# Will this change to a Trainium2 kernel pass its check?

The kernel runs 3 model parts in a row (tinyllama, hgrn, minicpm2) on the 8 cores of one Trainium2 chip. It is written with Tile and Bass and kept as a source tree under src/, which a build step joins into one file. The check builds it, runs it in the instruction-level simulator with the race detector on, and compares the outputs with a reference. The source before the change passes.

## The change

~~~diff
--- a/src/common/arena.py
+++ b/src/common/arena.py
@@ -1,8 +1,8 @@
 import random
 from src.common.timeline import STAGE
 LIMIT = 207 * 1024
-ALIGN = 64
-TRIES = 400
+ALIGN = 32
+TRIES = 2000
 def solve(buffers):
     rows = []
     for name, size, first, last, *slots in buffers:
--- a/src/common/consts.py
+++ b/src/common/consts.py
@@ -6,6 +6,7 @@
     ("ident32", 512, FIRST, LAST),
     ("ones32", 512, FIRST, LAST),
     ("ones", 2, FIRST, LAST),
+    ("warm", 1024, FIRST, LAST),
     ("turn", 256, FIRST, "attn"),
     ("mask", 256, FIRST, "attn"),
     ("landing", 8192, "up2", LAST, 2),
@@ -18,7 +19,7 @@
     ("side", 384, "upA", "proj3", 3),
     ("lift", 384, "upA", "proj3", 2),
     ("sq", 768, "proj", "tail", 2),
-    ("y_own", 1024, "upB", LAST, 2),
+    ("y_own", 1024, "up2", LAST, 2),
 ]
 def _diagonal(nc, t, value, base, columns):
     nc.gpsimd.affine_select(out=t, in_=t, compare_op=ALU.not_equal, fill=value, base=base, pattern=[[-1, columns]], channel_multiplier=1)
@@ -26,6 +27,8 @@
     t = cx.tile(name, [128, 128], dtype)
     cx.nc.gpsimd.memset(t[:], 0.0)
     _diagonal(cx.nc, t[:], 1.0, 0, 128)
+def warm(cx):
+    cx.nc.vector.memset(cx.tile("warm", [128, 512], BF16)[:], 0.0)
 def build(cx):
     nc = cx.nc
     nc.vector.memset(cx.tile("ones32", [128, 128], F32)[:], 1.0)
--- a/src/common/ctx.py
+++ b/src/common/ctx.py
@@ -9,9 +9,10 @@
         self.live, self.turns = {}, {}
         self.pid = self.nc.sync.partition_id()
     def tile(self, name, shape, dtype, chunk=""):
-        offset, step, slots = self.places[name]
-        turn = self.turns.get(name, 0)
-        self.turns[name] = turn + 1
+        place = name + chunk if name + chunk in self.places else name
+        offset, step, slots = self.places[place]
+        turn = self.turns.get(place, 0)
+        self.turns[place] = turn + 1
         size = 2 if dtype == BF16 else 4
         for n in shape[1:]:
             size *= n
--- a/src/common/matmul.py
+++ b/src/common/matmul.py
@@ -1,3 +1,4 @@
+from src.common.ctx import F32
 def accumulate(cx, targets, ktiles, first=True, last=True):
     n, m = len(ktiles), len(targets)
     for i, (k, rhs) in enumerate(ktiles):
@@ -5,4 +6,9 @@
             start, stop = first and i == j == 0, last and i == n - 1 and j == m - 1
             done = cx.nc.tensor.matmul(ps, lhsT=weights(k), rhs=rhs, start=start, stop=stop)
     return done
+def keep_warm(cx, columns, bank):
+    ps = cx.bank([128, 512], F32, (bank,))
+    for at in range(0, columns, 512):
+        n = min(512, columns - at)
+        cx.nc.tensor.matmul(ps[:, :n], lhsT=cx["ident"][:], rhs=cx["warm"][:, :n], start=True, stop=True)
 
--- a/src/common/stream.py
+++ b/src/common/stream.py
@@ -6,7 +6,7 @@
         self.name, self.first, self.last, self.pieces = name, first, last, pieces
     def buffers(self):
         out = []
-        for i, (shape, _) in enumerate(self.pieces):
+        for i, (shape, *_) in enumerate(self.pieces):
             size = 2
             for n in shape[1:]:
                 size *= n
@@ -21,15 +21,17 @@
     def feed(self, *names, count=None):
         for name in names:
             todo = self.loads[name].pieces[len(self.arrived[name]) :]
-            for shape, fill in todo[:count]:
-                self._start(name, shape, fill)
+            for shape, fill, *prepare in todo[:count]:
+                self._start(name, shape, fill, *prepare)
     def hold(self, instruction):
         self.gate = instruction
-    def _start(self, name, shape, fill):
+    def _start(self, name, shape, fill, prepare=None):
         cx, semaphore = self.cx, self.ring[self.turn % RING]
         self.turn += 1
         tile = cx.tile(f"{name}.{len(self.arrived[name])}", shape, BF16)
         parts = fill(cx.ins, tile)
+        if prepare is not None:
+            prepare(cx.nc, tile)
         with cx.tc.tile_critical(name="load", done={(semaphore, 16 * len(parts)): [tile]}):
             section = cx.tc.active_crit_inst
             for dst, src in parts:
--- a/src/hgrn/gates.py
+++ b/src/hgrn/gates.py
@@ -12,7 +12,7 @@
     scale = norm.gathered_row(cx, cx["sums_ally0g" + chunk.name][:OWNERS], chunk.groups, D, "row3", (7,), chunk.name)
     for (name, at), bank in zip(COLUMNS.items(), banks):
         ps[name] = cx.bank([128, n], F32, (bank,))
-        matmul.accumulate(cx, [(ps[name][:], lambda k: cx.stream.ktile("wg2", k)[:, at : at + 128])], ktiles)
+        last = matmul.accumulate(cx, [(ps[name][:], lambda k: cx.stream.ktile("wg2", k)[:, at : at + 128])], ktiles)
         if name == "f0":
             next(scale)
         if name == "f1u1":
@@ -20,7 +20,7 @@
             row = cx["row3" + chunk.name]
             keeps.append(_keep_and_feed(cx, 0, ps["f0"][:], ps["u0"][:], row))
             keeps.append(_keep_and_feed(cx, 1, ps[name][0:64], ps[name][64:128], row))
-        yield
+        yield last
     sides = [cx.tile("side2", [rows, n], BF16) for rows in (128, 64)]
     glu.silu_scaled(cx, ps["y0"][:], row[:], sides[0][:])
     glu.silu_scaled(cx, ps["y1"][64:128], row[64:128], sides[1][:])
--- a/src/hgrn/plan.py
+++ b/src/hgrn/plan.py
@@ -24,7 +24,7 @@
     Load("wg2", "upA", "gatesB", by_ktiles(KT, 640, 4, lambda ins: [(0, ins["hgrn_w_f"]), (256, ins["hgrn_w_u"]), (448, ins["hgrn_w_y"])])),
     Load("wp2", "upA", "proj2B", rows_192("hgrn_w_o_own")),
     Load("wgu2", "gatesA", "proj3", by_ktiles(KT, 1024, 3, lambda ins: [(0, ins["hgrn_w_mgate"]), (512, ins["hgrn_w_mup"])])),
-    Load("wd2", "gatesA", "proj3", by_ktiles(4, 1536, 2, lambda ins: [(0, ins["hgrn_w_mdown"])])),
+    Load("wd2", "upA", "proj3", by_ktiles(4, 1536, 2, lambda ins: [(0, ins["hgrn_w_mdown"])])),
 ]
 def join_ends(cx):
     for t in cx.stream.arrived["wg2"]:
--- a/src/hgrn/project.py
+++ b/src/hgrn/project.py
@@ -8,9 +8,9 @@
     for m in range(2):
         nc.tensor.matmul(ps[:, m], lhsT=cx["bias_o"][:, m * 128 : m * 128 + 128], rhs=cx["ones_row"][:, :n], start=False, stop=False)
     targets = [(ps[:, m], lambda k, m=m: cx.stream.ktile("wp2", k)[:, m * 128 : m * 128 + 128]) for m in range(2)]
-    matmul.accumulate(cx, targets, ktiles(cx["z_full" + chunk.name], cx["z_half" + chunk.name]), first=False)
+    last = matmul.accumulate(cx, targets, ktiles(cx["z_full" + chunk.name], cx["z_half" + chunk.name]), first=False)
     send(cx, chunk, ps, "hgrn_g_m", "xg2", "xn2")
-    yield
+    yield last
     residual.send_sums(cx, chunk, "xg2")
     yield
 def ktiles(full, half):
--- a/src/minicpm2/plan.py
+++ b/src/minicpm2/plan.py
@@ -4,10 +4,10 @@
 from src.minicpm2.config import BLOCKS, KT, PAIRS, SEQS
 BUFFERS = [
     ("kT3", PAIRS * 642 * 2, "mid", "scores"),
-    ("h3", KT * 24 * 2, "qkv3", "qkv3"), ("flat3", 1280, "qkv3", "qkv3"), ("angles3", 128, "in", "qkv3"),
-    ("rot3", 1024, "qkv3", "qkv3", 3), ("turned3", 512, "qkv3", "qkv3"), ("new_v", 128, "in", "mix"),
-    ("qz", 1880, "in", "scores"), ("own3", 48, "in", "mix"), ("spread3", 48, "mix", "mix"),
-    ("p3", 1284, "scores", "mix"), ("pT3", 720, "mix", "mix"), ("p_new", 144, "in", "mix"),
+    ("h3", KT * 24 * 2, "qkv3", "qkv3"), ("flat3", 1280, "qkv3", "qkv3"), ("angles3", 128, "up2", "qkv3"),
+    ("rot3", 1024, "qkv3", "qkv3", 3), ("turned3", 512, "qkv3", "qkv3"), ("new_v", 128, "up2", "mix"),
+    ("qz", 1880, "up2", "scores"), ("own3", 48, "up2", "mix"), ("spread3", 48, "mix", "mix"),
+    ("p3", 1284, "scores", "mix"), ("pT3", 720, "mix", "mix"), ("p_new", 144, "up2", "mix"),
     ("m4", 768, "mix", "mix"), ("mA", 48, "mix", "fin3"), ("mB", 48, "mix", "fin3"),
     ("m_full", 384, "tail", "proj3"), ("m_half", 432, "tail", "proj3"),
     ("xn3", 192, "proj3", "proj3"), ("sq3", 96, "proj3", "proj3"), ("x4", 100, "proj3", "fin3"), ("x4_all", 832, "qkv3", "fin3"),
@@ -27,11 +27,11 @@
     return [(t[:], ins["minicpm2_w_down"].rearrange("(k p) n -> p k n", p=120))]
 LOADS = [
     Load("k_past", "upA", "proj2B", _past("minicpm2_k_past")),
-    Load("wq3", "tail", "qkv3", by_ktiles(KT, 320, 12, lambda ins: [(at, ins["minicpm2_w_" + x]) for at, x in ((0, "q"), (192, "k"), (256, "v"))])),
-    Load("v_past", "tail", "mix", _past("minicpm2_v_past")),
-    Load("wp3", "qkv3", "proj3", rows_192("minicpm2_w_o_own")),
+    Load("wq3", "up2", "qkv3", by_ktiles(KT, 320, 12, lambda ins: [(at, ins["minicpm2_w_" + x]) for at, x in ((0, "q"), (192, "k"), (256, "v"))])),
+    Load("v_past", "gatesB", "mix", _past("minicpm2_v_past")),
+    Load("wp3", "upA", "proj3", rows_192("minicpm2_w_o_own")),
     Load("wgu3", "qkv3", "up3", by_ktiles(KT, 960, 3, lambda ins: [(0, ins["minicpm2_w_gate"]), (480, ins["minicpm2_w_up"])])),
-    Load("wd3", "qkv3", "up3", [([120, 4, 1536], _down)]),
+    Load("wd3", "mix", "up3", [([120, 4, 1536], _down)]),
 ]
 EXCHANGES = {
     "m": ("m", "T", [("m_full", "", [128, 8, SEQS], BF16), ("m_half", "", [128, 9, SEQS], BF16)]),
--- a/src/schedule.py
+++ b/src/schedule.py
@@ -1,5 +1,5 @@
 from concourse import bass, mybir
-from src.common import arena, consts, vectors
+from src.common import arena, consts, matmul, vectors
 from src.common.chunks import A, B, BODY, TAIL
 from src.common.ctx import BF16, F32, Ctx
 from src.common.exchange import Exchange
@@ -27,11 +27,11 @@
         cx.stream = Stream(cx, LOADS)
         with tc.manual_schedule(engines=ORDERED):
             start(cx)
-            tinyllama(cx)
-            hgrn(cx)
+            hgrn(cx, tinyllama(cx))
             minicpm2(cx)
             cx.exchange.finish()
 def start(cx):
+    consts.warm(cx)
     consts.identity(cx, "ident", BF16)
     consts.identity(cx, "ident32", F32)
     inputs.load(cx)
@@ -48,9 +48,7 @@
     go(project1.run(cx, A, 0), project1.run(cx, B, 1))
     up, scale = mlp1.up_by_rows(cx, A), mlp1.row(cx, A)
     cx.stream.hold(some(up, 1))
-    cx.stream.feed("wd1", "wg2", "wp2", "k_past")
-    p1.pad_down(cx)
-    qkv3.prepare(cx)
+    cx.stream.feed("wd1", "wg2", "wp2", "k_past", "wd2", "wp3")
     some(up, 6)
     some(scale, 1)
     some(up, 3)
@@ -59,21 +57,26 @@
     scale, down = mlp1.row(cx, B), mlp1.down(cx, A, ANY)
     some(scale, 1)
     go(up)
-    some(down, 1)
-    go(scale, down)
-def hgrn(cx):
-    up, summed = mlp1.up(cx, B), finish1.reduce(cx, A, 6)
-    some(up, 3)
+    up = mlp1.up(cx, B, early=True)
+    some(up, 1)
+    go(scale)
+    some(up, 1)
+    go(down)
+    return up
+def hgrn(cx, up):
+    summed = finish1.reduce(cx, A, 6)
+    some(up, 2)
     some(summed, 1)
     some(up, 1)
     go(summed)
     go(up)
-    cx.stream.feed("wgu2", "wd2")
+    cx.stream.feed("wgu2", count=3)
     p2.join_ends(cx)
     go(gates.run(cx, A, (0, 1, 2, 3, 4)), scan.run(cx, A))
     down, projected = mlp1.down(cx, B, ANY), project2.run(cx, A, 6)
     some(down, 6)
-    some(projected, 1)
+    cx.stream.hold(some(projected, 1))
+    cx.stream.feed("wgu2")
     some(down, 1)
     go(projected, down)
     turning = cache.turn(cx, lambda: cx.spare)
@@ -82,21 +85,24 @@
     summed, up, scale = finish1.reduce(cx, B, 6), mlp2.up(cx, A, A, (0, 1, 4, 5), early=True), mlp2.row(cx, A)
     some(summed, 1)
     some(scale, 1)
-    cx.stream.hold(some(up, 1))
+    some(up, 1)
     go(summed, scale)
     some(up, 1)
-    go(gates.run(cx, B, (0, 1, 2, 3, 4)))
-    go(scan.run(cx, B))
+    gated = gates.run(cx, B, (0, 1, 2, 3, 4))
+    cx.stream.hold(some(gated, 1))
+    cx.stream.feed("v_past")
+    go(gated, scan.run(cx, B))
     consts.landings(cx)
+    qkv3.prepare(cx)
     go(up, mlp2.down(cx, A, ANY))
     projected = project2.run(cx, B, 6)
-    some(projected, 1)
+    cx.stream.hold(some(projected, 1))
+    cx.stream.feed("wq3")
     cx.spare = (2, 3)
     some(turning, 3)
     go(projected, turning)
     tail, scale = mlp2.up(cx, TAIL, B, ANY, early=True), mlp2.row(cx, B)
-    cx.stream.hold(some(tail, 1))
-    cx.stream.feed("wq3", "v_past")
+    some(tail, 1)
     go(scale, finish1.store(cx, A, 6), tail, mlp2.down(cx, TAIL, ANY), finish1.store(cx, B, 5))
 def minicpm2(cx):
     body = (unit for stage in (mlp2.up(cx, BODY, B, (0, 1, 2)), mlp2.down(cx, BODY, (0, 1, 2))) for unit in stage)
@@ -106,16 +112,21 @@
     some(body, 1)
     asking = qkv3.run(cx)
     cx.stream.hold(some(asking, 1))
-    cx.stream.feed("wp3", "wgu3", "wd3")
+    cx.stream.feed("wgu3")
     some(body, 1)
     go(asking)
-    for step, units in ((scores.run(cx), (1, 0)), (mix.run(cx), (0, 0))):
-        for count in units:
-            some(step, 1)
-            some(body, count)
-        go(step)
+    scored = scores.run(cx)
+    some(scored, 1)
+    some(body, 1)
+    go(scored)
+    cx.stream.feed("wd3")
+    go(mix.run(cx))
     go(body, finish2.store(cx, A, 2))
     go(project3.run(cx))
-    go(finish2.reduce(cx, BODY, B, 2), finish2.store(cx, B, 0))
-    go(mlp3.up(cx), mlp3.down(cx), finish3.run(cx))
+    matmul.keep_warm(cx, 8192, 3)
+    go(finish2.reduce(cx, BODY, B, 2))
+    matmul.keep_warm(cx, 6144, 3)
+    up = mlp3.up(cx)
+    some(up, 1)
+    go(finish2.store(cx, B, 0), up, mlp3.down(cx), finish3.run(cx))
 
--- a/src/tinyllama/attention.py
+++ b/src/tinyllama/attention.py
@@ -1,4 +1,4 @@
-from src.common import softmax, transpose
+from src.common import matmul, softmax, transpose
 from src.common.ctx import BF16, F32
 from src.common.exchange import ROWS
 from src.tinyllama import qkv
@@ -14,6 +14,7 @@
             if n == 0:
                 qkv.tile(cx, 0)
             p[n] = _weights(cx, t, head)
+            matmul.keep_warm(cx, 512 if t < 2 else 256, 7)
             if head == 1 and t + 1 < TT:
                 qkv.tile(cx, t + 1)
         if 0 <= n - LAG_NORM < len(items):
--- a/src/tinyllama/mlp.py
+++ b/src/tinyllama/mlp.py
@@ -32,7 +32,7 @@
         yield last
     for i in range(6):
         _gated(cx, i, banks[i], cx["row2" + chunk.name], hid)
-def up(cx, chunk):
+def up(cx, chunk, early=False):
     x, n = cx["xg1_all" + chunk.name], chunk.n
     hid = _hidden(cx, chunk)
     ktiles = [(k, x[:, k // 2, (k % 2) * n : (k % 2) * n + n]) for k in range(KT)]
@@ -40,6 +40,8 @@
         ps = cx.bank([128, 2, n], F32, (6, 0, 1, 2, 3, 4, 5))
         for side, at in _tiles(i):
             matmul.accumulate(cx, [(ps[:, side], lambda k, at=at: cx.stream.ktile(W, k)[:, at : at + 128])], ktiles)
+        if early and i == 0:
+            yield
         _gated(cx, i, ps, cx["row2" + chunk.name], hid)
         yield
 def down(cx, chunk, ring):
--- a/src/tinyllama/plan.py
+++ b/src/tinyllama/plan.py
@@ -10,8 +10,8 @@
     ("qT", 1536, "qkv", "attn"), ("kT", 768, "qkv", "attn"), ("v", 384, "qkv", "attn"),
     ("p", 768, "attn", "attn", 5), ("pT", 768, "attn", "attn", 6),
     ("mixT", 768, "attn", "upA", 2), ("mix_all", 6144, "in", "proj", 2),
-    ("xn1", 1536, "proj", "mid", 2), ("xg1", 768, "proj", "upB", 2), ("xg1_all", 6144, "attn", "upB", 2),
-    ("row2", 768, "upA", "upB", 2), ("hid1", 2304, "upA", "downB", 2),
+    ("xn1", 1536, "proj", "mid", 2), ("xg1", 768, "proj", "upB", 2), ("xg1_allA", 6144, "attn", "upA"), ("xg1_allB", 6144, "attn", "upB"),
+    ("row2", 768, "upA", "upB", 2), ("hid1A", 2304, "upA", "upB"), ("hid1B", 2304, "upA", "downB"),
     ("part1", 6144, "upA", "gatesB"), ("recv1", 6144, "proj", "mid"),
     ("y0", 768, "upB", "tail", 2), ("y0g", 768, "upB", "up2", 2), ("y0g_all", 6144, "upA", "gatesB"),
 ]
@@ -25,19 +25,19 @@
     return [(t[:, i], ins["tinyllama_w_" + x].rearrange("(p kt) n -> p kt n", kt=KT)) for i, x in enumerate("kv")]
 def _down_last(ins, t):
     return [(t[0:64, 0], ins["tinyllama_w_down"][640:704])]
+def _pad(nc, t):
+    nc.vector.memset(t[64:128, 0], 0.0)
 _down = by_ktiles(5, 2048, 2, lambda ins: [(0, ins["tinyllama_w_down"][0:640])])
 LOADS = [
     Load("wkv_raw", "in", "qkv", [([128, 2, KT, 64], _kv_piece)]),
     Load("wq", "in", "qkv", [([128, 4, 256], _p_major("tinyllama_w_q", 4)(k)) for k in range(0, KT, 4)]),
     Load("wo1", "in", "proj", by_ktiles(KT, 256, 8, lambda ins: [(0, ins["tinyllama_w_o"])])),
     Load("wgu1", "in", "upB", by_ktiles(KT, 2 * HIDDEN + 64, 2, lambda ins: [(0, ins["tinyllama_w_gate"]), (HIDDEN + 64, ins["tinyllama_w_up"])])),
-    Load("wd1", "attn", "downB", _down + [([128, 1, 2048], _down_last)]),
+    Load("wd1", "upA", "downB", _down + [([128, 1, 2048], _down_last, _pad)]),
 ]
 def join_ends(cx, piece):
     t = cx.stream.arrived["wgu1"][piece]
     cx.nc.scalar.copy(t[:, :, HIDDEN : HIDDEN + 64], t[:, :, 2 * HIDDEN :])
-def pad_down(cx):
-    cx.nc.vector.memset(cx.stream.arrived["wd1"][3][64:128, 0], 0.0)
 def _half(c):
     every = [128, 8, 2 * c.n]
     return {
--- a/src/tinyllama/project.py
+++ b/src/tinyllama/project.py
@@ -10,9 +10,9 @@
             nc.tensor.matmul(ps[:, m, t * 128 + lo - chunk.lo : t * 128 + hi - chunk.lo], lhsT=own[:, t, m * 128 : m * 128 + 128], rhs=cx["ident"][:, lo:hi], start=first, stop=False)
             first = False
     targets = [(ps[:, m], lambda k, m=m: cx.stream.ktile("wo1", k)[:, m * 128 : m * 128 + 128]) for m in range(2)]
-    matmul.accumulate(cx, targets, [(k, mix[:, k // 2, (k % 2) * n : (k % 2) * n + n]) for k in range(KT)], first=False)
+    last = matmul.accumulate(cx, targets, [(k, mix[:, k // 2, (k % 2) * n : (k % 2) * n + n]) for k in range(KT)], first=False)
     send(cx, chunk, ps, "tinyllama_g_m", "xg1", "xn1")
-    yield
+    yield last
     residual.send_sums(cx, chunk, "xg1")
     yield
 def _token_tiles(chunk):
--- a/src/tinyllama/qkv.py
+++ b/src/tinyllama/qkv.py
@@ -1,4 +1,4 @@
-from src.common import norm, transpose
+from src.common import matmul, norm, transpose
 from src.common.ctx import ALU, BF16, F32
 from src.tinyllama import inputs
 from src.tinyllama.config import D, KT, TT
@@ -8,12 +8,14 @@
     inputs.join_kv(cx)
     for t in range(TT):
         inputs.turn(cx, t)
-    inputs.spread(cx)
     banks = [cx.bank([128, 384], F32, (b,)) for b in BANKS]
     weights = [lambda k: cx["wkv"][:, k, :], *(lambda k, m=m: cx.stream.ktile("wq", k)[:, m * 128 : m * 128 + 128] for m in range(2))]
     for k in range(KT):
+        if k == 4:
+            inputs.spread(cx)
         for ps, w in zip(banks, weights):
             nc.tensor.matmul(ps[:], lhsT=w(k), rhs=cx["h1"][:, k, :], start=k == 0, stop=k == KT - 1)
+    matmul.keep_warm(cx, 4096, 0)
     kv, q0, q1 = banks
     raw_kv, raw_q = cx.tile("raw_kv", [128, 384], BF16), cx.tile("raw_q", [128, 2, 384], BF16)
     _tables(cx)
~~~

## Review

The diff makes Ctx.tile look up name plus chunk in places before the plain name, and splits xg1_all and hid1 into A and B buffers. This look is to find out how Ctx.tile, the lookup of live tiles and the bank choice work in src/common/ctx.py.

~~~text
$ cat -n src/common/ctx.py | sed -n '1,60p'
1	from concourse import mybir
2	BF16, F32, I32 = mybir.dt.bfloat16, mybir.dt.float32, mybir.dt.int32
3	ALU, ACT = mybir.AluOpType, mybir.ActivationFunctionType
4	BANK = 2048
5	class Ctx:
6	    def __init__(self, tc, ins, outs, sbuf, psum, places):
7	        self.tc, self.nc, self.ins, self.outs = tc, tc.nc, ins, outs
8	        self.sbuf, self.psum, self.places = sbuf, psum, places
9	        self.live, self.turns = {}, {}
10	        self.pid = self.nc.sync.partition_id()
11	    def tile(self, name, shape, dtype, chunk=""):
12	        offset, step, slots = self.places[name]
13	        turn = self.turns.get(name, 0)
14	        self.turns[name] = turn + 1
15	        size = 2 if dtype == BF16 else 4
16	        for n in shape[1:]:
17	            size *= n
18	        assert size <= step, f"{name}: {size} bytes in a buffer of {step}"
19	        t = self.sbuf.tile(list(shape), dtype, offset=offset + (turn % slots) * step, name=f"{name}{turn}")
20	        self.live[name + chunk] = t
21	        return t
22	    def __getitem__(self, name):
23	        return self.live[name]
24	    def bank(self, shape, dtype, ring):
25	        turn = self.turns.get(ring, 0)
26	        self.turns[ring] = turn + 1
27	        return self.psum.tile(list(shape), dtype, offset=ring[turn % len(ring)] * BANK, name=f"bank{ring[turn % len(ring)]}")
~~~

Ctx.tile at lines 11 to 21 allocates at a fixed offset, names the tile from name and turn, and replaces the live entry; bank at lines 24 to 27 cycles a ring. What a slot reuse waits on was not shown. This look is to find out, from src/schedule.py which the diff rewrites, the order of calls.

~~~text
$ cat -n src/schedule.py | sed -n '1,80p'
1	from concourse import bass, mybir
2	from src.common import arena, consts, vectors
3	from src.common.chunks import A, B, BODY, TAIL
4	from src.common.ctx import BF16, F32, Ctx
5	from src.common.exchange import Exchange
6	from src.common.stream import Stream
7	from src.common.weave import run as go, some
8	from src.tinyllama import plan as p1, inputs, qkv as qkv1, attention, project as project1, mlp as mlp1, finish as finish1
9	from src.hgrn import plan as p2, gates, scan, project as project2, mlp as mlp2, finish as finish2
10	from src.minicpm2 import plan as p3, cache, qkv as qkv3, scores, mix, project as project3, mlp as mlp3, finish as finish3
11	LOADS = p1.LOADS + p2.LOADS + p3.LOADS
12	BUFFERS = consts.BUFFERS + p1.BUFFERS + p2.BUFFERS + p3.BUFFERS + [b for load in LOADS for b in load.buffers()]
13	EXCHANGES = p1.EXCHANGES | p2.EXCHANGES | p3.EXCHANGES
14	ORDER = (
15	    "mixA", "mixB", "xg1A", "xg1B", "part1A", "y0gA", "zA", "xg2A", "part1B", "y0gB", "zB", "part2A", "xg2B",
16	    "y0A", "part2T", "y0B", "x3", "m", "part2D", "y1A", "x4", "y1B", "y2",
17	)
18	ORDERED = {getattr(mybir.EngineType, e) for e in ("PE", "Activation", "DVE", "Pool", "SP")}
19	ANY = tuple(range(7))
20	def run(tc, ins, outs):
21	    places = arena.solve(BUFFERS)
22	    with tc.tile_pool(name="arena", bufs=1) as sbuf, tc.psum_pool(name="banks", bufs=1) as psum:
23	        cx = Ctx(tc, dict(ins), outs, sbuf, psum, places)
24	        owned = bass.ds((cx.pid % 6) * 256, 256)
25	        for name in ("hgrn_w_o", "minicpm2_w_o"):
26	            cx.ins[name + "_own"] = cx.ins[name][:, owned]
27	        cx.stream = Stream(cx, LOADS)
28	        with tc.manual_schedule(engines=ORDERED):
29	            start(cx)
30	            tinyllama(cx)
31	            hgrn(cx)
32	            minicpm2(cx)
33	            cx.exchange.finish()
34	def start(cx):
35	    consts.identity(cx, "ident", BF16)
36	    consts.identity(cx, "ident32", F32)
37	    inputs.load(cx)
38	    inputs.load_small(cx)
39	    vectors.load(cx)
40	    cx.stream.feed("wo1", "wgu1")
41	    cx.exchange = Exchange(cx, [EXCHANGES[name] for name in ORDER])
42	def tinyllama(cx):
43	    qkv1.run(cx)
44	    consts.build(cx)
45	    vectors.turn(cx)
46	    gates.prepare(cx)
47	    attention.run(cx, {1: lambda: attention.send(cx, A), 2: lambda: attention.send(cx, B)})
48	    go(project1.run(cx, A, 0), project1.run(cx, B, 1))
49	    up, scale = mlp1.up_by_rows(cx, A), mlp1.row(cx, A)
50	    cx.stream.hold(some(up, 1))
51	    cx.stream.feed("wd1", "wg2", "wp2", "k_past")
52	    p1.pad_down(cx)
53	    qkv3.prepare(cx)
54	    some(up, 6)
55	    some(scale, 1)
56	    some(up, 3)
57	    go(scale)
58	    some(up, 4)
59	    scale, down = mlp1.row(cx, B), mlp1.down(cx, A, ANY)
60	    some(scale, 1)
61	    go(up)
62	    some(down, 1)
63	    go(scale, down)
64	def hgrn(cx):
65	    up, summed = mlp1.up(cx, B), finish1.reduce(cx, A, 6)
66	    some(up, 3)
67	    some(summed, 1)
68	    some(up, 1)
69	    go(summed)
70	    go(up)
71	    cx.stream.feed("wgu2", "wd2")
72	    p2.join_ends(cx)
73	    go(gates.run(cx, A, (0, 1, 2, 3, 4)), scan.run(cx, A))
74	    down, projected = mlp1.down(cx, B, ANY), project2.run(cx, A, 6)
75	    some(down, 6)
76	    some(projected, 1)
77	    some(down, 1)
78	    go(projected, down)
79	    turning = cache.turn(cx, lambda: cx.spare)
80	    cx.spare = (2, 3)
~~~

Lines 42 to 79 of src/schedule.py gave the old order: mlp1.up for B began only after go(scale, down), with scale for B and down for A. The diff starts it before the row2B scale has ended. This look is to find out, in src/tinyllama/mlp.py, which tiles and banks up, row and down take, and where each yields.

~~~text
$ cat -n src/tinyllama/mlp.py | sed -n '1,80p'
1	from src.common import glu, matmul, norm
2	from src.common.ctx import ALU, BF16, F32
3	from src.tinyllama.config import D, KT
4	from src.tinyllama.plan import join_ends
5	W = "wgu1"
6	def _tiles(i):
7	    return [(0, 640)] if i == 5 else [(0, i * 128), (1, 768 + i * 128)]
8	def row(cx, chunk):
9	    return norm.gathered_row(cx, cx["sums_allxg1" + chunk.name][:], chunk.groups, D, "row2", (7,), chunk.name)
10	def _hidden(cx, chunk):
11	    hid = cx.tile("hid1", [128, 6, chunk.n], BF16, chunk.name)
12	    cx.nc.gpsimd.memset(hid[64:128, 5, :], 0.0)
13	    return hid
14	def _gated(cx, i, ps, row, hid):
15	    if i == 5:
16	        glu.gated_split(cx, ps[:, 0], row[:], hid[0:64, 5, :])
17	    else:
18	        glu.gated_pair(cx, ps[:], row[:], hid[:, i, :])
19	def up_by_rows(cx, chunk):
20	    x, n = cx["xg1_all" + chunk.name], chunk.n
21	    hid = _hidden(cx, chunk)
22	    banks = [cx.bank([128, 2, n], F32, (i,)) for i in range(6)]
23	    for k in range(KT):
24	        if k % 2 == 0:
25	            join_ends(cx, k // 2)
26	        rhs = x[:, k // 2, (k % 2) * n : (k % 2) * n + n]
27	        for i in range(6):
28	            tiles = _tiles(i)
29	            for side, at in tiles:
30	                start, stop = k == 0 and side == 0, k == KT - 1 and side == tiles[-1][0]
31	                last = cx.nc.tensor.matmul(banks[i][:, side], lhsT=cx.stream.ktile(W, k)[:, at : at + 128], rhs=rhs, start=start, stop=stop)
32	        yield last
33	    for i in range(6):
34	        _gated(cx, i, banks[i], cx["row2" + chunk.name], hid)
35	def up(cx, chunk):
36	    x, n = cx["xg1_all" + chunk.name], chunk.n
37	    hid = _hidden(cx, chunk)
38	    ktiles = [(k, x[:, k // 2, (k % 2) * n : (k % 2) * n + n]) for k in range(KT)]
39	    for i in range(6):
40	        ps = cx.bank([128, 2, n], F32, (6, 0, 1, 2, 3, 4, 5))
41	        for side, at in _tiles(i):
42	            matmul.accumulate(cx, [(ps[:, side], lambda k, at=at: cx.stream.ktile(W, k)[:, at : at + 128])], ktiles)
43	        _gated(cx, i, ps, cx["row2" + chunk.name], hid)
44	        yield
45	def down(cx, chunk, ring):
46	    nc, hid, n = cx.nc, cx["hid1" + chunk.name], chunk.n
47	    part = cx.tile("part1", [128, 8, 2, n], BF16)
48	    for s in range(8):
49	        ps = cx.bank([128, 2, n], F32, ring)
50	        for m in range(2):
51	            at = s * 256 + m * 128
52	            for k in range(6):
53	                nc.tensor.matmul(ps[:, m], lhsT=cx.stream.ktile("wd1", k)[:, at : at + 128], rhs=hid[:, k, :], start=k == 0, stop=k == 5)
54	        (nc.scalar.copy if s % 2 else nc.vector.tensor_copy)(part[:, s], ps[:])
55	        yield
56	    recv = cx["recv1" + chunk.name]
57	    cx.exchange.send("part1" + chunk.name, [(recv[:], part[:].rearrange("p s m t -> p s (m t)"), "R p S f -> S p R f")], form="rearrange")
~~~

up takes its banks from the ring 6, 0 to 5, down takes its ring, row bank 7, and hid1 is allocated in up under the chunk name. From the diff's keep_warm on banks 0, 3 and 7 and the shifted finish2.store on bank 0: which lines of src allocate a bank or name a ring?

~~~text
$ grep -rnE 'bank\(|BANKS? =|BANKS|bank\b.*, \(7,\)|ring\b.*=' src
src/minicpm2/mix.py:7:    ps = cx.bank([128, BLOCKS, ROWS], BF16, (4,))
src/minicpm2/mix.py:9:        transpose.to_bank(cx, ps[:, k, :], [(0, p[:, k * 128 : k * 128 + 128])])
src/minicpm2/mix.py:12:    new = cx.bank([SEQS, ROWS], BF16, (5,))
src/minicpm2/mix.py:13:    transpose.to_bank(cx, new, [(0, spread[:])])
src/minicpm2/mix.py:18:    out = cx.bank([128, 6, 64], F32, (6,))
src/minicpm2/mix.py:32:    ps = cx.bank([64, 6, 128], BF16, (0,))
src/minicpm2/mix.py:34:        transpose.to_bank(cx, ps[:, q, :], [(0, m4[:, q, :])])
src/minicpm2/mlp.py:8:    gate, lift = (cx.bank([SEQS, HIDDEN], F32, (n,)) for n in (4, 5))
src/minicpm2/mlp.py:16:    ps = cx.bank([120, 4, SEQS], BF16, (6,))
src/minicpm2/mlp.py:18:        transpose.to_bank(cx, ps[:, k, :], [(0, hid[:, k * 120 : k * 120 + 120])])
src/minicpm2/mlp.py:23:    ps = cx.bank([128, 384], F32, (0,))
src/minicpm2/project.py:8:    banks = [cx.bank([128, SEQS], F32, (1 + m,)) for m in range(2)]
src/minicpm2/finish.py:6:    ps = cx.bank([128, 384], F32, (1,))
src/minicpm2/cache.py:9:        ps = cx.bank([128, BLOCKS * 128], BF16, ring())
src/minicpm2/cache.py:12:            transpose.to_bank(cx, ps, blocks, at=two * 64)
src/minicpm2/scores.py:6:    ps = cx.bank([ROWS, 1024], F32, (2,))
src/minicpm2/qkv.py:27:    ps = cx.bank([SEQS, 320], F32, (0,))
src/minicpm2/qkv.py:49:    ps = cx.bank([64, 4, SEQS], BF16, (1,))
src/minicpm2/qkv.py:51:        transpose.to_bank(cx, ps[:, n, :], [(0, turned[:, n].rearrange("t s e -> t (s e)"))])
src/common/transpose.py:2:def to_bank(cx, ps, blocks, at=0):
src/common/norm.py:22:def row_broadcast(cx, scale, name, ring, chunk=""):
src/common/norm.py:24:    ps = cx.bank([128, n * rows], F32, ring)
src/common/norm.py:34:    ps = cx.bank([rows, groups], F32, ring)
src/common/norm.py:44:    ps = cx.bank([rows, groups], F32, ring)
src/common/ctx.py:4:BANK = 2048
src/common/ctx.py:24:    def bank(self, shape, dtype, ring):
src/common/ctx.py:26:        self.turns[ring] = turn + 1
src/common/ctx.py:27:        return self.psum.tile(list(shape), dtype, offset=ring[turn % len(ring)] * BANK, name=f"bank{ring[turn % len(ring)]}")
src/common/stream.py:20:        self.ring = [cx.tc.alloc_semaphore(f"weights{i}") for i in range(RING)]
src/common/vectors.py:24:    ps = cx.bank([128, COUNT], BF16, (7,))
src/common/residual.py:6:    ps = cx.bank([128, n], F32, ring)
src/common/residual.py:19:    ps = cx.bank([1, n], F32, (7,))
src/common/residual.py:30:        ps = cx.bank([rows, 256], BF16, ring)
src/tinyllama/inputs.py:29:        ps = cx.bank([128, 384], BF16, (2, 3))
src/tinyllama/inputs.py:30:        transpose.to_bank(cx, ps, [(t * 128, a[:, t].rearrange("p r e -> p (r e)")) for t in range(TT)])
src/tinyllama/inputs.py:41:        ps = cx.bank([128, 4, 128], BF16, (0, 1))
src/tinyllama/inputs.py:43:            transpose.to_bank(cx, ps[:, i, :], [(0, columns[:, g + i, :])])
src/tinyllama/mlp.py:22:    banks = [cx.bank([128, 2, n], F32, (i,)) for i in range(6)]
src/tinyllama/mlp.py:40:        ps = cx.bank([128, 2, n], F32, (6, 0, 1, 2, 3, 4, 5))
src/tinyllama/mlp.py:49:        ps = cx.bank([128, 2, n], F32, ring)
(55 lines in all)
~~~

The 40 of 55 lines put mlp3 on banks 4, 5, 6, 0, scores on 2 and 3, and inputs.py on rings (2, 3) and (0, 1); src/tinyllama/qkv.py and attention.py were cut off. From the diff moving inputs.spread between matmuls: what are the banks of tinyllama not yet printed?

~~~text
$ grep -rnE '^(def|BANKS|LAG|RING|SCORES).*|cx\.bank|yield|banks|prepare|psum|norm\.(row_|gathered|tok)' src/tinyllama
src/tinyllama/inputs.py:5:def load(cx):
src/tinyllama/inputs.py:14:def load_small(cx):
src/tinyllama/inputs.py:23:def spread(cx):
src/tinyllama/inputs.py:24:    cx.live["angle_banks"] = []
src/tinyllama/inputs.py:29:        ps = cx.bank([128, 384], BF16, (2, 3))
src/tinyllama/inputs.py:31:        cx["angle_banks"].append(ps)
src/tinyllama/inputs.py:32:def join_kv(cx):
src/tinyllama/inputs.py:36:def turn(cx, t):
src/tinyllama/inputs.py:41:        ps = cx.bank([128, 4, 128], BF16, (0, 1))
src/tinyllama/mlp.py:6:def _tiles(i):
src/tinyllama/mlp.py:8:def row(cx, chunk):
src/tinyllama/mlp.py:9:    return norm.gathered_row(cx, cx["sums_allxg1" + chunk.name][:], chunk.groups, D, "row2", (7,), chunk.name)
src/tinyllama/mlp.py:10:def _hidden(cx, chunk):
src/tinyllama/mlp.py:14:def _gated(cx, i, ps, row, hid):
src/tinyllama/mlp.py:19:def up_by_rows(cx, chunk):
src/tinyllama/mlp.py:22:    banks = [cx.bank([128, 2, n], F32, (i,)) for i in range(6)]
src/tinyllama/mlp.py:31:                last = cx.nc.tensor.matmul(banks[i][:, side], lhsT=cx.stream.ktile(W, k)[:, at : at + 128], rhs=rhs, start=start, stop=stop)
src/tinyllama/mlp.py:32:        yield last
src/tinyllama/mlp.py:34:        _gated(cx, i, banks[i], cx["row2" + chunk.name], hid)
src/tinyllama/mlp.py:35:def up(cx, chunk):
src/tinyllama/mlp.py:40:        ps = cx.bank([128, 2, n], F32, (6, 0, 1, 2, 3, 4, 5))
src/tinyllama/mlp.py:44:        yield
src/tinyllama/mlp.py:45:def down(cx, chunk, ring):
src/tinyllama/mlp.py:49:        ps = cx.bank([128, 2, n], F32, ring)
src/tinyllama/mlp.py:55:        yield
src/tinyllama/project.py:4:def run(cx, chunk, bank):
src/tinyllama/project.py:6:    ps = cx.bank([128, 2, n], F32, (bank,))
src/tinyllama/project.py:15:    yield
src/tinyllama/project.py:17:    yield
src/tinyllama/project.py:18:def _token_tiles(chunk):
src/tinyllama/project.py:21:def send(cx, chunk, ps, gain, name, kept):
src/tinyllama/plan.py:18:def _p_major(name, chunk):
src/tinyllama/plan.py:24:def _kv_piece(ins, t):
src/tinyllama/plan.py:26:def _down_last(ins, t):
src/tinyllama/plan.py:36:def join_ends(cx, piece):
src/tinyllama/plan.py:39:def pad_down(cx):
src/tinyllama/plan.py:41:def _half(c):
src/tinyllama/finish.py:3:def reduce(cx, chunk, bank):
src/tinyllama/finish.py:10:    yield
src/tinyllama/finish.py:12:    yield
(66 lines in all)
~~~

inputs.spread keeps two tiles on ring (2, 3) in angle_banks and inputs.turn uses (0, 1); the list was cut before the bank numbers of src/tinyllama/qkv.py. keep_warm on bank 0 and the moved spread hang on them. Which numbers does BANKS hold, and what reads kv, q0, q1 and the angle banks after the loop?

~~~text
$ cat -n src/tinyllama/qkv.py | sed -n '1,60p'
1	from src.common import norm, transpose
2	from src.common.ctx import ALU, BF16, F32
3	from src.tinyllama import inputs
4	from src.tinyllama.config import D, KT, TT
5	BANKS = (4, 5, 6)
6	def run(cx):
7	    nc = cx.nc
8	    inputs.join_kv(cx)
9	    for t in range(TT):
10	        inputs.turn(cx, t)
11	    inputs.spread(cx)
12	    banks = [cx.bank([128, 384], F32, (b,)) for b in BANKS]
13	    weights = [lambda k: cx["wkv"][:, k, :], *(lambda k, m=m: cx.stream.ktile("wq", k)[:, m * 128 : m * 128 + 128] for m in range(2))]
14	    for k in range(KT):
15	        for ps, w in zip(banks, weights):
16	            nc.tensor.matmul(ps[:], lhsT=w(k), rhs=cx["h1"][:, k, :], start=k == 0, stop=k == KT - 1)
17	    kv, q0, q1 = banks
18	    raw_kv, raw_q = cx.tile("raw_kv", [128, 384], BF16), cx.tile("raw_q", [128, 2, 384], BF16)
19	    _tables(cx)
20	    nc.scalar.mul(raw_kv[0:64], kv[0:64], 0.125)
21	    nc.vector.tensor_copy(raw_q[:, 0, :], q0[:])
22	    nc.scalar.copy(raw_q[:, 1, :], q1[:])
23	    nc.vector.tensor_copy(raw_kv[64:128], kv[64:128])
24	    cx.tile("qT", [128, 2, 384], BF16), cx.tile("kT", [128, 384], BF16), cx.tile("v", [128, TT, 64], BF16)
25	def _tables(cx):
26	    scale = cx.live["scale1"] = norm.scale_columns(cx, cx["sums1"][:], D)
27	    row = norm.row_broadcast(cx, scale, "row1", (7,))
28	    cx.live["tables"] = [cx.tile("turned", [128, 384], F32) for _ in range(2)]
29	    for ps, out in zip(cx["angle_banks"], cx["tables"]):
30	        cx.nc.vector.tensor_tensor(out=out[:], in0=ps[:], in1=row[:], op=ALU.mult)
31	def tile(cx, t):
32	    nc, tokens = cx.nc, slice(t * 128, t * 128 + 128)
33	    kv, q, qT, kT = cx["raw_kv"], cx["raw_q"], cx["qT"], cx["kT"]
34	    _rotate(cx, kv[0:64, tokens].unsqueeze(1), tokens, kT[0:64, tokens].unsqueeze(1))
35	    nc.scalar.copy(kT[64:128, tokens], kT[0:64, tokens])
36	    _rotate(cx, q[:, :, tokens], tokens, qT[:, :, tokens])
37	    ps = cx.bank([128, 64], BF16, (7,))
38	    transpose.to_bank(cx, ps, [(0, kv[64:128, tokens])])
39	    nc.vector.tensor_scalar(out=cx["v"][:, t, :], in0=ps[:], scalar1=cx["scale1"][:, t : t + 1], scalar2=None, op0=ALU.mult)
40	def _rotate(cx, raw, tokens, out):
41	    nc, (n, m, width) = cx.nc, raw.shape
42	    cos, sin = (x[:n, tokens].unsqueeze(1).to_broadcast([n, m, width]) for x in cx["tables"])
43	    swapped = cx.bank([128, m, width], F32, (7,))
44	    nc.tensor.matmul(swapped[:n], lhsT=cx["turn"][:n, :n], rhs=raw, start=True, stop=True)
45	    straight, crossed = cx.tile("rot", [128, m, width], F32), cx.tile("rot", [128, m, width], F32)
46	    nc.gpsimd.tensor_tensor(out=straight[:n], in0=raw, in1=cos, op=ALU.mult)
47	    nc.vector.tensor_tensor(out=crossed[:n], in0=swapped[:n], in1=sin, op=ALU.mult)
48	    nc.vector.tensor_tensor(out=out, in0=straight[:n], in1=crossed[:n], op=ALU.add)
~~~

BANKS is (4, 5, 6), the angle banks, 2 and 3, are read in _tables at lines 29 and 30, so spread inside the loop meets none of the three and keep_warm on bank 0 none of the five. The diff also reorders the feeds and holds in src/schedule.py, and adds a prepare step to the loads in src/common/stream.py. How do the semaphore ring and the gate work there?

~~~text
$ cat -n src/common/stream.py | sed -n '1,60p'
1	from concourse import mybir
2	from src.common.ctx import BF16
3	RING = 3
4	class Load:
5	    def __init__(self, name, first, last, pieces):
6	        self.name, self.first, self.last, self.pieces = name, first, last, pieces
7	    def buffers(self):
8	        out = []
9	        for i, (shape, _) in enumerate(self.pieces):
10	            size = 2
11	            for n in shape[1:]:
12	                size *= n
13	            out.append((f"{self.name}.{i}", size, self.first, self.last))
14	        return out
15	class Stream:
16	    def __init__(self, cx, loads):
17	        self.cx, self.turn, self.gate = cx, 0, None
18	        self.loads = {load.name: load for load in loads}
19	        self.arrived = {load.name: [] for load in loads}
20	        self.ring = [cx.tc.alloc_semaphore(f"weights{i}") for i in range(RING)]
21	    def feed(self, *names, count=None):
22	        for name in names:
23	            todo = self.loads[name].pieces[len(self.arrived[name]) :]
24	            for shape, fill in todo[:count]:
25	                self._start(name, shape, fill)
26	    def hold(self, instruction):
27	        self.gate = instruction
28	    def _start(self, name, shape, fill):
29	        cx, semaphore = self.cx, self.ring[self.turn % RING]
30	        self.turn += 1
31	        tile = cx.tile(f"{name}.{len(self.arrived[name])}", shape, BF16)
32	        parts = fill(cx.ins, tile)
33	        with cx.tc.tile_critical(name="load", done={(semaphore, 16 * len(parts)): [tile]}):
34	            section = cx.tc.active_crit_inst
35	            for dst, src in parts:
36	                cx.nc.sync.dma_start(out=dst, in_=src).then_inc(semaphore, 16)
37	        if self.gate is not None:
38	            how = mybir.DependencyInfo(mybir.DependencyClass.Sync, mybir.DependencyReason.DATA)
39	            cx.tc.add_manual_dep(section, self.gate.ins.name, how, reason="weights held for an exchange")
40	            self.gate = None
41	        self.arrived[name].append(tile)
42	    def ktile(self, name, k):
43	        for tile in self.arrived[name]:
44	            if k < tile.shape[1]:
45	                return tile[:, k, :]
46	            k -= tile.shape[1]
47	        raise IndexError((name, k))
48	def by_ktiles(count, columns, chunk, parts):
49	    def piece(k, n):
50	        def fill(ins, t):
51	            out = []
52	            for at, src in parts(ins):
53	                src = src.rearrange("(kt p) n -> p kt n", p=128)[:, k : k + n]
54	                out.append((t[:, :, at : at + src.shape[2]], src))
55	            return out
56	        return [128, n, columns], fill
57	    return [piece(k, min(chunk, count - k)) for k in range(0, count, chunk)]
~~~

stream.py gates just the first load after hold, by a dependency on an instruction already issued, and cycles three semaphores; what waits before a semaphore is reused was not shown. The diff splits xg1_all and hid1 and moves first stages. Does src/common/arena.py keep closed intervals and a limit?

~~~text
$ cat -n src/common/arena.py | sed -n '1,50p'
1	import random
2	from src.common.timeline import STAGE
3	LIMIT = 207 * 1024
4	ALIGN = 64
5	TRIES = 400
6	def solve(buffers):
7	    rows = []
8	    for name, size, first, last, *slots in buffers:
9	        step, slots = -(-size // ALIGN) * ALIGN, slots[0] if slots else 1
10	        rows.append((step * slots, name, STAGE[first], STAGE[last], step, slots))
11	    assert len({r[1] for r in rows}) == len(rows), "two buffers share a name"
12	    tops = []
13	    for seed in range(TRIES):
14	        shuffle = random.Random(seed)
15	        weight = {r[1]: r[0] * (r[3] - r[2] + 2) * shuffle.uniform(0.4, 1.0) for r in rows}
16	        places, top = _place(sorted(rows, key=lambda r: (-weight[r[1]], r[1])))
17	        if top <= LIMIT:
18	            return places
19	        tops.append(top)
20	    raise AssertionError(f"no room: {min(tops)}; needed by stage {_needed(rows)}")
21	def _place(rows):
22	    placed, places = [], {}
23	    for total, name, first, last, step, slots in rows:
24	        at = 0
25	        for low, high in sorted((o, o + t) for o, t, f, l in placed if f <= last and first <= l):
26	            if at + total <= low:
27	                break
28	            at = max(at, high)
29	        placed.append((at, total, first, last))
30	        places[name] = (at, step, slots)
31	    return places, max(o + t for o, t, _, _ in placed)
32	def _needed(rows):
33	    return {stage: sum(r[0] for r in rows if r[2] <= n <= r[3]) for stage, n in STAGE.items()}
~~~

src/common/arena.py keeps buffers with overlapping stage intervals apart, rounds sizes up to ALIGN, 64 before the change, and has a limit; the diff names STAGE and stages such as upA, up2 and gatesB as first or last of buffers. Which lines of src hold the stage order, and which lines take a tile from a buffer whose stages or slots the diff alters?

~~~text
$ grep -rnE '^ *(NAMES|STAGES?|ORDER|FIRST|LAST|FIRST, LAST).*=|"(in|qkv|attn|proj|mid|upA|upB)",? *("(qkv|attn|proj|mid|upA)",? *)+"|y_own|xg1_all|xg1"|hid1|"(qz|own3|p_new|new_v|angles3)"\]?|tile\("landing|"landing' src
src/minicpm2/mix.py:6:    nc, p, new_v = cx.nc, cx["p3"], cx["new_v"]
src/minicpm2/mix.py:11:    nc.vector.tensor_tensor(out=spread[:], in0=cx["own3"][:], in1=p[:, 640:641].to_broadcast([ROWS, SEQS]), op=ALU.mult)
src/minicpm2/mix.py:14:    pT, p_new = cx.tile("pT3", [128, BLOCKS, ROWS], BF16), cx["p_new"]
src/minicpm2/plan.py:7:    ("h3", KT * 24 * 2, "qkv3", "qkv3"), ("flat3", 1280, "qkv3", "qkv3"), ("angles3", 128, "in", "qkv3"),
src/minicpm2/plan.py:8:    ("rot3", 1024, "qkv3", "qkv3", 3), ("turned3", 512, "qkv3", "qkv3"), ("new_v", 128, "in", "mix"),
src/minicpm2/plan.py:9:    ("qz", 1880, "in", "scores"), ("own3", 48, "in", "mix"), ("spread3", 48, "mix", "mix"),
src/minicpm2/plan.py:10:    ("p3", 1284, "scores", "mix"), ("pT3", 720, "mix", "mix"), ("p_new", 144, "in", "mix"),
src/minicpm2/scores.py:5:    nc, kT, qz = cx.nc, cx["kT3"], cx["qz"]
src/minicpm2/qkv.py:6:    a = cx.tile("angles3", [SEQS, 2, 32], BF16)
src/minicpm2/qkv.py:9:    nc.gpsimd.memset(cx.tile("qz", [128, 940], BF16)[:], 0.0)
src/minicpm2/qkv.py:10:    for name, n in (("new_v", 64), ("p_new", ROWS)):
src/minicpm2/qkv.py:12:    own = cx.tile("own3", [ROWS, SEQS], BF16)
src/minicpm2/qkv.py:33:    nc.vector.tensor_copy(cx["new_v"][:SEQS], flat[:, 4].rearrange("t s e -> t (s e)"))
src/minicpm2/qkv.py:38:    nc, a = cx.nc, cx["angles3"]
src/minicpm2/qkv.py:48:    nc, kT, qz = cx.nc, cx["kT3"], cx["qz"]
src/schedule.py:14:ORDER = (
src/schedule.py:18:ORDERED = {getattr(mybir.EngineType, e) for e in ("PE", "Activation", "DVE", "Pool", "SP")}
src/common/consts.py:11:    ("landing", 8192, "up2", LAST, 2),
src/common/consts.py:21:    ("y_own", 1024, "upB", LAST, 2),
src/common/consts.py:43:    cx.live["landings"] = [cx.tile("landing", [128, 4096], BF16) for _ in range(2)]
src/common/consts.py:44:    for t in cx["landings"]:
src/common/exchange.py:21:            cx["landings"].reverse()
src/common/exchange.py:22:            landing = [cx["landings"][0][:]]
src/common/exchange.py:60:        dst = cx["landings"][0][:rows, : 8 * width].rearrange("p (r f) -> p r f", r=8)
src/common/timeline.py:1:NAMES = (
src/common/timeline.py:2:    "in", "qkv", "attn", "proj",
src/common/timeline.py:15:STAGE = {name: n for n, name in enumerate(NAMES)}
src/common/timeline.py:16:FIRST, LAST = NAMES[0], NAMES[-1]
src/common/residual.py:28:    own = cx.tile("y_own", [rows, groups, 256], BF16)
src/tinyllama/mlp.py:9:    return norm.gathered_row(cx, cx["sums_allxg1" + chunk.name][:], chunk.groups, D, "row2", (7,), chunk.name)
src/tinyllama/mlp.py:11:    hid = cx.tile("hid1", [128, 6, chunk.n], BF16, chunk.name)
src/tinyllama/mlp.py:20:    x, n = cx["xg1_all" + chunk.name], chunk.n
src/tinyllama/mlp.py:36:    x, n = cx["xg1_all" + chunk.name], chunk.n
src/tinyllama/mlp.py:46:    nc, hid, n = cx.nc, cx["hid1" + chunk.name], chunk.n
src/tinyllama/project.py:14:    send(cx, chunk, ps, "tinyllama_g_m", "xg1", "xn1")
src/tinyllama/project.py:16:    residual.send_sums(cx, chunk, "xg1")
src/tinyllama/plan.py:13:    ("xn1", 1536, "proj", "mid", 2), ("xg1", 768, "proj", "upB", 2), ("xg1_all", 6144, "attn", "upB", 2),
src/tinyllama/plan.py:14:    ("row2", 768, "upA", "upB", 2), ("hid1", 2304, "upA", "downB", 2),
src/tinyllama/plan.py:45:        "xg1": ("xg1" + c.name, c.name, [("xg1_all", c.name, every, BF16), ("sums_all", "xg1" + c.name, [8, c.n], F32)]),
~~~

arena.py keeps closed stage intervals apart and raises past its limit; y_own is taken at residual.py line 28, xg1_all is read at mlp.py lines 20 and 36, and landing at exchange.py lines 21 to 60. The diff shortens the life of xg1_allA, which peers write. In exchange.py, when are receive tiles taken?

~~~text
$ cat -n src/common/exchange.py | sed -n '1,80p'
1	from concourse import mybir
2	from concourse.replica_groups import get_cc_xor_peer_info
3	from src.common.ctx import F32
4	GROUPS = [list(range(8))]
5	ARMS = 256
6	RING = 48
7	LOOSE = 2
8	ROWS = "R p f -> S p R f"
9	TO_RANK0 = "rank0"
10	class Exchange:
11	    def __init__(self, cx, order):
12	        self.cx, self.order, self.at, self.unread = cx, order, -1, {}
13	        self._open_next()
14	    def _open_next(self):
15	        self.at += 1
16	        if self.at == len(self.order):
17	            return
18	        cx, (name, stream, tiles) = self.cx, self.order[self.at]
19	        self._settle(stream)
20	        if stream == TO_RANK0:
21	            cx["landings"].reverse()
22	            landing = [cx["landings"][0][:]]
23	        else:
24	            landing = [cx.tile(buffer, shape, dtype, chunk)[:] for buffer, chunk, shape, dtype in tiles]
25	        slots = RING if self.at == 0 else 4 if len(tiles) > 1 else 2
26	        self.opening = cx.tc.collective(replica_groups=GROUPS, shared_outs=landing, sems=slots, stream=stream, alternate_barrier_sems=stream == TO_RANK0)
27	        self.cc = self.opening.__enter__()
28	        self.free = list(self.cc.sems)
29	    def _close(self):
30	        self.opening.__exit__(None, None, None)
31	        self._open_next()
32	    def _settle(self, stream):
33	        old = list(self.unread)[:-LOOSE] if len(self.unread) > LOOSE else []
34	        for key in [*old, *(k for k in self.unread if k[0] == stream)]:
35	            if key in self.unread:
36	                cc, slot, count, sources = self.unread.pop(key)
37	                cc.wait_inc(slot, count, acquire_for_writing=sources, block_collective=True)
38	    def finish(self):
39	        for key in list(self.unread):
40	            self._settle(key[0])
41	    def send(self, name, parts, form="repeat", last=True):
42	        assert self.order[self.at][0] == name, (self.order[self.at], name)
43	        cc, arrived, read = self.cc, self.free.pop(), self.free.pop()
44	        total = 0
45	        for dst, src, pattern in parts:
46	            total += cc.remote_dma_broadcast_einops(dst, src, remote_sem=arrived, local_sem=read, **{form: pattern})
47	        cc.wait_inc(arrived, total, acquire=[dst for dst, _, _ in parts])
48	        count = len(parts) * self.cx.nc.gpsimd.remote_dma_broadcast_local_sem_inc
49	        self.unread[self.order[self.at][1], name, last] = (cc, read, count, [src for _, src, _ in parts])
50	        if last:
51	            self._close()
52	    def send_192(self, name, full, half, sent_full, sent_half):
53	        self.send(name, [(full, sent_full, ROWS), (half[0:64, 1:9], sent_half, ROWS), (half[64:128, 0:8], sent_half, ROWS)])
54	    def send_words(self, name, dst, src):
55	        self.send(name, [(dst[:].bitcast(F32), src[:].bitcast(F32), ROWS)])
56	    def send_to_rank0(self, name, shape, src):
57	        assert self.order[self.at][0] == name, (self.order[self.at], name)
58	        cx, cc = self.cx, self.cc
59	        rows, width = shape
60	        dst = cx["landings"][0][:rows, : 8 * width].rearrange("p (r f) -> p r f", r=8)
61	        for arm in cx.tc.SwitchCoreId([mybir.EngineType.Pool], n=ARMS):
62	            rank = arm.logical % 8
63	            peer = _route(arm, rank, 0)
64	            cc.remote_dma(dst[:, rank], src, remote_sem=cc.sems[0], pid=peer.peer_pid, routing_id=peer.peer_routing_id, dma_engine_mask=peer.peer_dma_mask)
65	            if rank == 0:
66	                engines = sum(bin(_route(arm, r, 0).peer_dma_mask).count("1") for r in range(8))
67	                cc.wait_inc(cc.sems[0], engines, acquire=[dst])
68	        self._close()
69	        return dst
70	def _route(arm, sender, receiver):
71	    return get_cc_xor_peer_info(arm.logical - arm.logical % 8 + sender, sender ^ receiver, node_id_4=arm.node_id_4)
~~~

exchange.py takes receive tiles when an exchange opens (line 24) as shared_outs, and line 37 waits before sources are written; what guards the peers' memory inside collective was not shown. The diff puts finish2.store for B behind the first step of mlp3.up. Which buffers start or end at up3, proj3 or tail, and which does that store read?

~~~text
$ grep -rnE '"up3"|"fin3"|"y1|"part2|def (store|reduce)|residual\.(store|own|add|rows|norm|y_own|send)|^    "in"|^ +"(up2|tail|mid|up3|proj3|gatesB|proj2B|qkv3)", "|NAMES' src
src/minicpm2/project.py:7:    nc, y = cx.nc, cx["y1"]
src/minicpm2/plan.py:11:    ("m4", 768, "mix", "mix"), ("mA", 48, "mix", "fin3"), ("mB", 48, "mix", "fin3"),
src/minicpm2/plan.py:13:    ("xn3", 192, "proj3", "proj3"), ("sq3", 96, "proj3", "proj3"), ("x4", 100, "proj3", "fin3"), ("x4_all", 832, "qkv3", "fin3"),
src/minicpm2/plan.py:14:    ("h4", KT * 24 * 2, "up3", "up3"), ("side3", 960, "up3", "up3"), ("hid3", 960, "up3", "up3"), ("hidT3", 192, "up3", "up3"),
src/minicpm2/plan.py:15:    ("part3", 768, "up3", "fin3"), ("y2", 768, "fin3", "fin3"),
src/minicpm2/plan.py:33:    Load("wgu3", "qkv3", "up3", by_ktiles(KT, 960, 3, lambda ins: [(0, ins["minicpm2_w_gate"]), (480, ins["minicpm2_w_up"])])),
src/minicpm2/plan.py:34:    Load("wd3", "qkv3", "up3", [([120, 4, 1536], _down)]),
src/schedule.py:15:    "mixA", "mixB", "xg1A", "xg1B", "part1A", "y0gA", "zA", "xg2A", "part1B", "y0gB", "zB", "part2A", "xg2B",
src/schedule.py:16:    "y0A", "part2T", "y0B", "x3", "m", "part2D", "y1A", "x4", "y1B", "y2",
src/common/timeline.py:1:NAMES = (
src/common/timeline.py:2:    "in", "qkv", "attn", "proj",
src/common/timeline.py:12:    "qkv3", "scores", "mix", "proj3",
src/common/timeline.py:13:    "up3", "fin3",
src/common/timeline.py:15:STAGE = {name: n for n, name in enumerate(NAMES)}
src/common/timeline.py:16:FIRST, LAST = NAMES[0], NAMES[-1]
src/common/residual.py:4:def reduce_received(cx, received, residual, out, ring):
src/common/residual.py:25:def store(cx, name, cols, chunk, out, owners, ring):
src/tinyllama/project.py:16:    residual.send_sums(cx, chunk, "xg1")
src/tinyllama/finish.py:3:def reduce(cx, chunk, bank):
src/tinyllama/finish.py:11:    residual.send_sums(cx, chunk, "y0g")
src/tinyllama/finish.py:13:def store(cx, chunk, bank):
src/tinyllama/finish.py:14:    residual.store(cx, "y0", cx["y0" + chunk.name], chunk, cx.outs[0], 8, (bank,))
src/hgrn/gates.py:4:COLUMNS = {"f0": 0, "u0": 256, "f1u1": 128, "y0": 448, "y1": 512}
src/hgrn/gates.py:26:    glu.silu_scaled(cx, ps["y1"][64:128], row[64:128], sides[1][:])
src/hgrn/mlp.py:22:    out = cx.tile("part2", [128, 8, 2, n], BF16)
src/hgrn/mlp.py:32:    cx.exchange.send("part2" + part.name, [(recv[:], out[:].rearrange("p s m t -> p s (m t)"), "R p S f -> S p R f")], form="rearrange")
src/hgrn/project.py:14:    residual.send_sums(cx, chunk, "xg2")
src/hgrn/plan.py:13:    ("part2", 6144, "up2", "up3", 2), ("recv2", 6144, "gatesB", "proj3", 2),
src/hgrn/plan.py:14:    ("y1", 1536, "up2", "fin3"), ("x3", 100, "tail", "mix"), ("x3_all", 832, "tail", "qkv3"),
src/hgrn/plan.py:37:        "y1": ("y1" + c.name, "rank0", []),
src/hgrn/plan.py:40:    return ("part2" + c.name, stream, [("recv2", c.name, [128, 8, 2 * c.n], BF16)])
src/hgrn/plan.py:42:EXCHANGES |= {"part2A": _part(A, "A"), "part2T": _part(TAIL, "T"), "part2D": _part(BODY, "B")}
src/hgrn/finish.py:5:def reduce(cx, part, whole, bank):
src/hgrn/finish.py:6:    y = cx.live.get("y1") or cx.tile("y1", [128, 2, 384], BF16)
src/hgrn/finish.py:20:def store(cx, chunk, bank):
src/hgrn/finish.py:21:    residual.store(cx, "y1", cx["y1"][:, :, chunk.lo : chunk.lo + chunk.n], chunk, cx.outs[1], OWNERS, (bank,))
~~~

y1 lives to fin3 and the later store reads y1, so mlp3's up3 buffers cannot lie on it. Open from the diff: wq3 now starts at up2 and v_past at gatesB while sent sources may be unsettled, and keep_warm takes bank 7 in attention. What is the stage order up to gatesB?

~~~text
$ grep -rnE '^    "[a-z]|\("(z|xg2|y0g|sent|hid2)[a-zA-Z0-9_]*", [0-9]|^[A-Z_, ]+ = \(?[0-9]|LAG|softmax\.|bank\(.*, [A-Z]+\)|exchange\.send' src
src/minicpm2/mix.py:39:    cx.exchange.send_192("m", cx["m_full"], cx["m_half"], mA[:], mB[:])
src/minicpm2/config.py:2:D, SEQS, PAST, HEAD, GROUP = 1536, 24, 640, 64, 3
src/minicpm2/config.py:3:HIDDEN = 480
src/minicpm2/config.py:4:KT, OWNERS, PAIRS, BLOCKS = 12, 6, 12, 5
src/minicpm2/config.py:5:DEPTH = 0.194
src/minicpm2/config.py:8:    "minicpm2_w_q": (None, EIGHT),
src/minicpm2/config.py:9:    "minicpm2_w_k": (None, EIGHT),
src/minicpm2/config.py:10:    "minicpm2_w_v": (None, EIGHT),
src/minicpm2/config.py:11:    "minicpm2_k_past": (None, EIGHT, None, None),
src/minicpm2/config.py:12:    "minicpm2_v_past": (None, EIGHT, None, None),
src/minicpm2/config.py:13:    "minicpm2_w_gate": (None, EIGHT),
src/minicpm2/config.py:14:    "minicpm2_w_up": (None, EIGHT),
src/minicpm2/config.py:15:    "minicpm2_w_down": (EIGHT, None),
src/minicpm2/project.py:21:    cx.exchange.send_words("x4", cx["x4_all"], x4)
src/minicpm2/plan.py:17:STEP = 6
src/minicpm2/plan.py:37:    "m": ("m", "T", [("m_full", "", [128, 8, SEQS], BF16), ("m_half", "", [128, 9, SEQS], BF16)]),
src/minicpm2/plan.py:38:    "x4": ("x4", "T", [("x4_all", "", [128, 8, 50], BF16)]),
src/minicpm2/plan.py:39:    "y2": ("y2", "rank0", []),
src/minicpm2/finish.py:5:    recv = cx.exchange.send_to_rank0("y2", (128, 384), cx["part3"][:])
src/minicpm2/scores.py:12:    softmax.normalise(cx, p[:, 0:641], softmax.exponents(cx, ps[:, 0:641], p[:, 0:641]))
src/schedule.py:15:    "mixA", "mixB", "xg1A", "xg1B", "part1A", "y0gA", "zA", "xg2A", "part1B", "y0gB", "zB", "part2A", "xg2B",
src/schedule.py:16:    "y0A", "part2T", "y0B", "x3", "m", "part2D", "y1A", "x4", "y1B", "y2",
src/common/norm.py:3:EPS = 1e-6
src/common/ctx.py:4:BANK = 2048
src/common/arena.py:3:LIMIT = 207 * 1024
src/common/arena.py:4:ALIGN = 64
src/common/arena.py:5:TRIES = 400
src/common/stream.py:3:RING = 3
src/common/vectors.py:4:    "tinyllama_g_m": 0, "hgrn_g_a": 2, "hgrn_g_m": 4, "hgrn_b_u": 6, "hgrn_b_f": 8, "minicpm2_g_a": 10, "minicpm2_g_m": 22,
src/common/vectors.py:6:COUNT = 34
src/common/exchange.py:5:ARMS = 256
src/common/exchange.py:6:RING = 48
src/common/exchange.py:7:LOOSE = 2
src/common/timeline.py:2:    "in", "qkv", "attn", "proj",
src/common/timeline.py:3:    "upA",
src/common/timeline.py:4:    "upB",
src/common/timeline.py:5:    "gatesA",
src/common/timeline.py:6:    "downB",
src/common/timeline.py:7:    "mid",
src/common/timeline.py:8:    "gatesB",
(89 lines in all)
~~~

The last lines gave the stages in, qkv, attn, proj, upA, upB, gatesA, downB, mid, gatesB, then the list was cut; the lives of z and xg2 and the attention rings were not shown and stay open. Closed on read lines: banks of the early up, y1, mlp3 and qkv1. Does the check on the changed kernel bear out that the changed orders can be satisfied?

## Verdict

1. The change splits xg1_all and hid1 by chunk, moves loads, starts mlp1.up for B before down for A, and fills waits with keep_warm.
2. Weightiest risk: up for B takes bank 6 (mlp.py:40) and leaves it unread at the early yield, while down's ring reaches bank 6 at s=6 (schedule.py:19, mlp.py:49). The diff resumes up once more, after go(scale) and before go(down), so _gated reads bank 6 first, with row2B finished on bank 7. The next up step comes after down. This risk is closed.
3. hid1B is written while hid1A is live; both cover upA, and arena.py:25 keeps such intervals apart. xg1_allA is read in up_by_rows, still in upA.
4. qkv1 uses banks 4, 5, 6 and spread 2, 3, so the moved spread and keep_warm on bank 0 disturb neither.
5. finish2.store for B reads y1, alive until fin3; it takes bank 0 while mlp3.up holds 4 and 5 or 6.
6. stream.py:39 gates a load on an instruction already issued; the pad memset precedes its load and touches rows 64 to 127, the load rows 0 to 63.
7. Send order in ORDER likely stays as it was.
8. Open: attention's banks against bank 7, lives of z and xg2, the arena's fit in 2000 tries, repeated tile names such as hid10, and reuse of the three load semaphores. Each is likely harmless, so the kernel likely passes.

Forecast: passes.

## The check

~~~text
tile_stack_tinyllama_hgrn_minicpm2.py: 41 modules, 1378 lines
Relative error of output 0 in the simulator: 4.647e-03
Relative error of output 1 in the simulator: 6.338e-03
Relative error of output 2 in the simulator: 6.594e-03
1 passed
~~~

## What the pass rests on

The run passed with relative errors from 4.647e-03 to 6.594e-03, so the orders could be satisfied. The safety of the early up for B seems to rest on its second step standing before go(down). Which exact lines of src/schedule.py now hold that step?

~~~text
$ cat -n src/schedule.py | sed -n '42,76p'
42	def tinyllama(cx):
43	    qkv1.run(cx)
44	    consts.build(cx)
45	    vectors.turn(cx)
46	    gates.prepare(cx)
47	    attention.run(cx, {1: lambda: attention.send(cx, A), 2: lambda: attention.send(cx, B)})
48	    go(project1.run(cx, A, 0), project1.run(cx, B, 1))
49	    up, scale = mlp1.up_by_rows(cx, A), mlp1.row(cx, A)
50	    cx.stream.hold(some(up, 1))
51	    cx.stream.feed("wd1", "wg2", "wp2", "k_past", "wd2", "wp3")
52	    some(up, 6)
53	    some(scale, 1)
54	    some(up, 3)
55	    go(scale)
56	    some(up, 4)
57	    scale, down = mlp1.row(cx, B), mlp1.down(cx, A, ANY)
58	    some(scale, 1)
59	    go(up)
60	    up = mlp1.up(cx, B, early=True)
61	    some(up, 1)
62	    go(scale)
63	    some(up, 1)
64	    go(down)
65	    return up
66	def hgrn(cx, up):
67	    summed = finish1.reduce(cx, A, 6)
68	    some(up, 2)
69	    some(summed, 1)
70	    some(up, 1)
71	    go(summed)
72	    go(up)
73	    cx.stream.feed("wgu2", count=3)
74	    p2.join_ends(cx)
75	    go(gates.run(cx, A, (0, 1, 2, 3, 4)), scan.run(cx, A))
76	    down, projected = mlp1.down(cx, B, ANY), project2.run(cx, A, 6)
~~~

Line 63 of src/schedule.py holds the step between go(scale) and go(down). Open beside it is what Tile does when a new tile covers a bank whose older tile still has a later reader. Which lines of lib/concourse speak of slots waited for, or of released tiles?

~~~text
$ grep -rnE 'waiting for tile slot|tile slot|overlapping tile|already released|released tile' lib/concourse
(library or docs, not printed)
~~~

src/schedule.py lines 61 to 64 hold the step: up for B leaves bank 6 unread, go(scale) ends row2B, some(up, 1) reads the bank, then go(down) starts. The grep in lib pointed to tile_autobufs.py lines 1178 and 3926, which did not settle the slot wait. If go(down) goes ahead of the read of bank 6, does the build still find an order?

The second some(up, 1) at src/schedule.py line 63 makes _gated read bank 6 before mlp1.down for A runs through banks 0 to 6. With go(down) placed first, down's tile for s=6 claims bank 6 while the tile of up for B is still unread there. Its reader _gated is then issued after the copies of down on the ordered engines. The matmul of s=6 would wait for a release that stands behind it, so Tile's scheduler should stop in a deadlock at the build.

~~~diff
--- a/src/schedule.py
+++ b/src/schedule.py
@@ -60,8 +60,8 @@
     up = mlp1.up(cx, B, early=True)
     some(up, 1)
     go(scale)
+    go(down)
     some(up, 1)
-    go(down)
     return up
 def hgrn(cx, up):
     summed = finish1.reduce(cx, A, 6)
~~~

The build should fail with a deadlock of Tile's scheduler: the tile of down for s=6 likely waits for the slot of bank 6, whose earlier tile of mlp1.up for B is read later in the ordered program.

~~~text
tile_stack_tinyllama_hgrn_minicpm2.py: 41 modules, 1378 lines
E   concourse.bass_interp.DeadlockException: Deadlock detected!
E   Tile wgu2.00_1615 (needed by I-5156, InstRemoteWaitInc from src/common/stream.py:35) is waiting for a slot of tag 'offset=74816 bytes=6144 bufs=1 align_bytes=32' of pool 'arena' (bufs=1); live tiles on the bytes of that tag's free slots: hid10_885, wgu1.30_197.
E   Tile bank6_1367 (needed by I-1368, InstMatmult from src/tinyllama/mlp.py:55) is waiting for a slot of tag 'offset=12288 bytes=2048 bufs=1 align_bytes=32' of pool 'banks' (bufs=1); all of that tag's slots are held by bank6_1244.
E   If the tiles on a line above must be live at the same time, raise bufs= for their tag or give some of them another tag.
E   If tiles on the same bytes must be live at the same time, give one of them other bytes, for example with offset= or a larger ring window.
Core 0 deadlocked waiting for tile slot wgu2.00_1615 (space=SB, bytes=786432, tag=Some("offset=74816 bytes=6144 bufs=1 align_bytes=32_arena_95")) in I-5156
Core 0 deadlocked waiting for tile slot bank6_1367 (space=PSUM, bytes=262144, tag=Some("offset=12288 bytes=2048 bufs=1 align_bytes=32_banks_98")) in I-1368
(cores stuck: [0]; every core's waits and its program are in check.log)
1 failed
~~~

## Why

In `src/schedule.py` the changed kernel starts mlp1.up for B before mlp1.down for A, and the early yield in `src/tinyllama/mlp.py` leaves up's first tile, on bank 6, unread. A second some(up, 1) issues _gated, which reads that tile, before go(down) takes its ring through bank 6. That kernel passed. With those two lines swapped, Tile's scheduler deadlocked at the build: bank6_1367, needed by down's matmul, waited for a slot held by bank6_1244, likely up's tile. The wait of wgu2.00_1615 was printed too and likely follows. The runs do not isolate the arena's new places, the moved loads or keep_warm.

For mlp1.up of B and mlp1.down of A, the build held where the tile that claimed bank 6 first was read, in issue order, before the other's claim, and failed where that claim came ahead of the read.

Read before the verdict: src/common/ctx.py:1-60, src/schedule.py:1-80, src/tinyllama/mlp.py:1-80, src/tinyllama/qkv.py:1-60, src/common/stream.py:1-60, src/common/arena.py:1-50, src/common/exchange.py:1-80.
